# Will this change to a Trainium2 kernel pass its check?

The kernel runs 4 model parts in a row (deberta, fastc, griffin, zamba) on the 8 cores of one Trainium2 chip. It is written with Tile and Bass and kept as a source tree under src/, which a build step joins into one file. The check builds it, runs it in the instruction-level simulator with the race detector on, and compares the outputs with a reference. The source before the change passes.

## The change

~~~diff
--- a/src/common/heads.py
+++ b/src/common/heads.py
@@ -13,7 +13,7 @@
         m, at = h // 2, E * (h % 2)
         for half in range(2):
             r = slice(4 * half, 4 * half + 4)
-            mm = nc.tensor.matmul(psum(h)[:, r, :], lhsT=qT[at : at + E, m, :], rhs=keys[at : at + E, m, r, :], start=True, stop=True)
+            mm = nc.tensor.matmul(psum(h)[:, r, :], lhsT=qT[at : at + E, m, :], rhs=keys[at : at + E, r, m, :], start=True, stop=True)
         mm.then_inc(k.scored, 1)
     def maximum(h):
         top = st[0:T, h : h + 1]
--- a/src/deberta/plan.py
+++ b/src/deberta/plan.py
@@ -1,7 +1,7 @@
 from src.common.arena import BF, F32, GA, GB, LAST, WORK
 from src.deberta.config import C, D, FF, OWN, T
 def place(k):
-    k.place_all(GA, [("keys", (128, C, 8, OWN), BF), ("values", (128, C, D), BF)])
+    k.place_all(GA, [("keys", (128, 8, C, OWN), BF), ("values", (128, C, D), BF)])
     k.place_all(GB, [(f"pos{j}", (128, 3, D), BF) for j in range(4)] + [(n, (1, D), BF) for n in ("row_bo", "row_bdown", "row_gm", "row_bm")])
     k.place_all(LAST, [("stat", (128, 64), F32), ("y0", (128, D), BF), ("vrows", (128, 128), BF), ("vrows1", (128, 128), BF), ("vrows2", (128, 128), BF)])
     end = k.place_all(WORK, OWN_TENSORS)
--- a/src/fastc/plan.py
+++ b/src/fastc/plan.py
@@ -3,7 +3,7 @@
 def place(k):
     k.place_all(LAST + 2560, [("rope", (128, 4, T), F32), ("rot", (128, 128), BF), ("fropein", (128, 2, 32), BF), ("frope4", (128, 2, 4, 32), BF)])
     k.place("f_rows", (128, 2, D), BF, LAST + 5248)
-    k.place_all(GB, [("f_keys", (128, C, 8, OWN), BF), ("f_values", (128, BLOCKS, D), BF), ("f_diag", (128, TAPS * C, 128), BF)])
+    k.place_all(GB, [("f_keys", (128, 8, C, OWN), BF), ("f_values", (128, BLOCKS, D), BF), ("f_diag", (128, TAPS * C, 128), BF)])
     k.place("y1", (128, D), BF, LAST + 256)
     end = k.place_all(WORK, OWN_TENSORS)
     assert end <= LAST, end - WORK
--- a/src/griffin/inproj.py
+++ b/src/griffin/inproj.py
@@ -3,6 +3,7 @@
 from src.griffin.load import column, in_views
 ALU = mybir.AluOpType
 ACT = mybir.ActivationFunctionType
+PIECES = (((0, 2, 0, PART), (2, 1, 0, 64)), ((2, 1, 64, PART), (3, 2, 0, PART), (5, 1, 0, 32)))
 BANKS = ((0, 1, 4, 5, 2), (3, 6, 7, 4, 5))
 def begin(k, n):
     p, a, v, g = n
@@ -11,10 +12,14 @@
     k.nc.tensor.wait_ge(k.pool, g + 2)
     return p, a, v, g + 2
 def project(k, w, bank, count, t):
-    ps = k.bank(bank)[0:count, 0:M]
-    for c in range(4):
-        h = k["g_h"][:, c, :, :].rearrange("p r t -> p (r t)")[:, t * M : t * M + M]
-        mm = k.nc.tensor.matmul(ps, lhsT=w[:, c, :], rhs=h, start=c == 0, stop=c == 3)
+    ps, at = k.bank(bank)[0:count, 0:M], 0
+    for core, some, lo, hi in PIECES[t]:
+        h = k["g_h"][:, core : core + some, :, lo:hi]
+        width = some * (hi - lo)
+        for c in range(4):
+            out = ps[:, at : at + width].rearrange("p (r t) -> p r t", r=some)
+            mm = k.nc.tensor.matmul(out, lhsT=w[:, c, :], rhs=h[:, :, c, :], start=c == 0, stop=c == 3)
+        at += width
     mm.then_inc(k.pe, 1)
     return ps
 def branches(k, n, t, ws, done):
--- a/src/griffin/plan.py
+++ b/src/griffin/plan.py
@@ -2,7 +2,7 @@
 from src.griffin.config import A, B, CH, FF, FIRST, GU, KC, M, N, PART, TAPS, UD
 def place(k):
     branches = lambda kind, t: [(f"g_{kind}a{t}", (128, 8, M), BF), (f"g_{kind}b{t}", (128, 2, M), BF)]
-    k.place_all(GA, [("g_h", (128, 4, 8, PART), BF), *branches("s", 0), *branches("s", 1), ("g_x1", (128, 8, PART), BF)])
+    k.place_all(GA, [("g_h", (128, 8, 4, PART), BF), *branches("s", 0), *branches("s", 1), ("g_x1", (128, 8, PART), BF)])
     k.place_all(GB, [*branches("u", 0), *branches("u", 1)])
     k.place_all(GB, [t for i in range(2) for t in ((f"g_x2{i}", (128, 8, M), BF), (f"g_ss8{i}", (8, M), F32))])
     k.place_all(GB + 10240, [(f"g_hid0{m}", (128, 8, M), BF) for m in range(3)])
@@ -11,9 +11,10 @@
     assert top <= LAST, top - WORK
     end = k.place_all(WORK, OWN_TENSORS)
     assert end <= WORK + 31744, end - WORK
+    k.place("g_x2T1", (128, M), F32, LAST + 2560)
     k.place_all(LAST - 2048, [t for i in range(2) for t in ((f"y2T{i}", (128, M), BF), (f"y2rows{i}", (128, 2, 128), BF))])
 HALVES = [t for i in range(2) for t in ((f"g_uca{i}", (128, M), BF), (f"g_ucb{i}", (128, M), BF), (f"g_gsa{i}", (128, M), BF), (f"g_gsb{i}", (128, M), BF))]
-HALVES += [t for i in range(2) for t in ((f"g_x2T{i}", (128, M), F32), (f"g_x2b{i}", (128, M), BF), (f"g_ssrow{i}", (1, M), F32), (f"g_rs{i}", (128, M), F32))]
+HALVES += [t for i in range(2) for t in ((f"g_x2b{i}", (128, M), BF), (f"g_ssrow{i}", (1, M), F32), (f"g_rs{i}", (128, M), F32))]
 HALVES += [(f"g_hid{i}{m}own", (128, M), BF) for i in range(2) for m in range(3)]
 OWN_TENSORS = [
     ("g_upa", (128, N + 4), BF),
@@ -23,6 +24,7 @@
     *[(f"g_{x}{t}", (128, M), F32) for x in ("keep", "ti", "root") for t in "ab"],
     ("g_traila", (128, N), F32),
     ("g_trailb", (128, N), F32),
+    ("g_x2T0", (128, M), F32),
     ("g_sq", (128, M), BF),
     ("g_gate", (128, M), F32),
     ("g_gel", (128, M), F32),
--- a/src/schedule.py
+++ b/src/schedule.py
@@ -65,7 +65,7 @@
         n = d_qkv.values(k, n, ws, done)
         f_load.load_small(k, done)
         close(k, done, n, "ident twice rev ones ones32 half cols0 stat x16 xT qT vrows vrows2 w0 w1 w2 banks0 banks1 banks2 banks3")
-    gather(k, k["keys"][:], k["keys_own"][:], "R p m t -> S p m R t")
+    gather(k, k["keys"][:], k["keys_own"][:], "R p m t -> S p R m t")
     gather(k, k["values"][:], k["values_own"][0:96, :], "R (c i) f -> S (R i) c f", c=6)
     with section(k, "d_main") as done:
         nc.sync.wait_ge(k.scored, 1)
@@ -100,7 +100,7 @@
         names = " cols2 g_c g_diaga g_diagb z_heads z_headf z_eps z_skip z_tri z_diag ident twice ones half stat w0 w1 w2 w3 w4 w5"
         close(k, done, n, f_plan.FIRST_PART + names + " banks0 banks1 banks2 banks3")
     hold(k, past_deberta)
-    keys = send(k, k["f_keys"][:], k["f_keys_own"][:], "R p m t -> S p m R t")
+    keys = send(k, k["f_keys"][:], k["f_keys_own"][:], "R p m t -> S p R m t")
     values = send(k, k["f_values"][:], k["f_values_own"][0:96, :], "R (c i) f -> S (R i) c f", c=6)
     receive(k, keys)
     receive(k, values, hold=True)
@@ -131,7 +131,7 @@
         n = g_handover.prepare(k, n, done)
         names = " cols2 ident twice ones half stat w0 w2 w3 w7 w8 w9 w10 w11 banks0 banks1 banks2 banks3"
         close(k, done, n, f_plan.REST + names)
-    gather(k, k["g_h"][:], k["g_hs"][:], "R p c t -> S p c R t")
+    gather(k, k["g_h"][:], k["g_hs"][:], "R p c t -> S p R c t")
     scatter(k, k["g_x1"][:], k["g_xs"][:], "R p S t -> S p R t")
 def griffin(k, ws):
     nc, halves, start = k.nc, range(2), (0, 0, 0, 0)
@@ -141,6 +141,10 @@
         n = g_inproj.begin(k, n)
         for t in halves:
             n = g_inproj.branches(k, n, t, ws, done)
+        nc.sync.wait_ge(k.pe, 1)
+        z_loads = z_plan.loads(k)
+        for i in range(3, 5):
+            ws.load(28 + i, z_loads[i], done)
         close(k, done, n, "g_h g_upa g_upb g_diaga g_diagb g_sidea g_sideb w0 w5 w6 banks0 banks1 banks2 banks3")
         n = z_fold.fold_in(k, n, ws, (*z_fold.PG, *z_fold.DT))
         close(k, done, n, "cols2 w4 z_wdt")
@@ -151,10 +155,6 @@
         for t in halves:
             n = g_gates.gates(k, n if t else start, t, ws)
             n = g_gates.recur(k, n, t, done)
-        nc.sync.wait_ge(k.pe, 4)
-        z_loads = z_plan.loads(k)
-        for i in range(3, 5):
-            ws.load(28 + i, z_loads[i], done)
         names = " ".join(f"g_{x}{tile}{t}" for x in ("u", "uc") for tile in "ab" for t in halves)
         close(k, done, n, f"{names} {tiles('keep')} {tiles('ti')} {tiles('root')} {tiles('trail')} {tiles('side')} w1 g_c banks0 banks1 banks2")
     for t in halves:
@@ -174,24 +174,27 @@
             n = g_mlp.row_scales(k, n if t else start, t)
             for m in range(3):
                 n = g_mlp.hidden(k, n, t, m, ws, done)
-        nc.sync.wait_ge(k.pe, 8)
+        close(k, done, n, "g_x20 g_x21 g_ss80 g_ss81 g_rs0 g_rs1 g_gate g_gel g_c ones32 w2 w3 banks0 banks1 banks2 banks3")
+    hid = lambda t: [send(k, k[f"g_hid{t}{m}"][:], k[f"g_hid{t}{m}own"][:], "R p t -> S p R t") for m in range(3)]
+    for ticket in hid(0):
+        receive(k, ticket)
+    with section(k, "g_down0") as done:
+        n = g_mlp.down(k, start, 0, ws, done)
+        nc.scalar.preload_act_table_set("natural_log_exp_and_others")
+        close(k, done, n, "g_hid00 g_hid01 g_hid02 g_x2T0 ident w3 banks2 banks3")
+    receive(k, send(k, k["z_x"][:], k["y2T0"][:], "R p t -> S p R t"), hold=True)
+    for ticket in hid(1):
+        receive(k, ticket)
+    rows = lambda t: send(k, k["y2all"][256 * t : 256 * t + 256, :], k[f"y2rows{t}"][:], "R p j f -> S (j p) (R f)")
+    receive(k, rows(0))
+    gather(k, k["y1all"][:, :], k["y1"][4:100, :], "R p f -> S (R p) f")
+    return rows
+def zamba(k, ws, rows):
+    nc, z_loads = k.nc, z_plan.loads(k)
+    with section(k, "z_mix") as done:
+        nc.sync.wait_ge(k.pe, 1)
         for i in range(5, 7):
             ws.load(28 + i, z_loads[i], done)
-        close(k, done, n, "g_x20 g_x21 g_ss80 g_ss81 g_rs0 g_rs1 g_gate g_gel g_c ones32 w2 w3 banks0 banks1 banks2 banks3")
-    for t in halves:
-        for m in range(3):
-            gather(k, k[f"g_hid{t}{m}"][:], k[f"g_hid{t}{m}own"][:], "R p t -> S p R t")
-    with section(k, "g_down") as done:
-        for t in halves:
-            n = g_mlp.down(k, n if t else start, t, ws, done)
-        nc.scalar.preload_act_table_set("natural_log_exp_and_others")
-        names = " ".join(f"g_hid{t}{m}" for t in halves for m in range(3))
-        close(k, done, n, names + " g_x2T0 g_x2T1 ident w3 banks2 banks3")
-    receive(k, send(k, k["z_x"][:], k["y2T0"][:], "R p t -> S p R t"), hold=True)
-    return [send(k, k["y1all"][:, :], k["y1"][4:100, :], "R p f -> S (R p) f")] + [send(k, k["y2all"][256 * t : 256 * t + 256, :], k[f"y2rows{t}"][:], "R p j f -> S (j p) (R f)") for t in halves]
-def zamba(k, ws, rows):
-    with section(k, "z_mix") as done:
-        k.nc.sync.wait_ge(k.pe, 4)
         n = z_inproj.project(k, (0, 0, 0, 0), ws)
         n = z_ssd.mix(k, n, done)
         names = "z_x z_sq z_rs z_gate z_tmp z_up z_val z_put z_get z_link z_fade z_m z_ssown z_s z_diag z_tri z_skip z_headf z_eps z_wdt ones"
@@ -199,12 +202,16 @@
     for i in range(2):
         gather(k, k[f"z_v{i}"][:], k[f"z_own{i}"][:], "R p h t -> S p R h t")
     gather(k, k["z_ss"][:], k["z_ssown"][:], "R p i -> S p R i")
-    for ticket in rows:
-        receive(k, ticket)
     mine = k["y2all"][0:256, bass.ds((k.pid_sp % 4) * 256, 256)].rearrange("(j p) n -> p j n", p=128)
-    k.nc.sync.dma_start(out=k["z_res"][:], in_=mine)
-    for i in range(3):
-        store(k, i)
+    nc.sync.dma_start(out=k["z_res"][:], in_=mine)
+    for i in range(2):
+        store(k, i, slice(0, 768))
+    store(k, 2, slice(0, 256))
+    with section(k, "g_down1") as done:
+        n = g_mlp.down(k, (0, 0, 0, 0), 1, ws, done)
+        close(k, done, n, "g_hid10 g_hid11 g_hid12 g_x2T1 ident w3 banks2 banks3")
+    receive(k, rows(1))
+    store(k, 2, slice(256, 512))
     with section(k, "z_out") as done:
         n = z_fold.fold_out(k, (0, 0, 0, 0), ws)
         n = z_outproj.project(k, n, ws, done)
@@ -212,9 +219,9 @@
     for j in range(2):
         gather(k, k[f"y3all{j}"][:], k[f"y3{j}"][:], "R p n -> S p R n")
         out = k.outs[3][128 * j : 128 * j + 128, :].rearrange("p (r n) -> p r n", n=256)
-        (k.nc.sync, k.nc.scalar)[j].dma_start(out=out, in_=k[f"y3all{j}"][:])
-def store(k, i):
+        (nc.sync, nc.scalar)[j].dma_start(out=out, in_=k[f"y3all{j}"][:])
+def store(k, i, rows):
     half = k.outs[i].shape[1] // 2
     for f in (slice(0, half), slice(half, 2 * half)):
-        k.nc.sync.dma_start(out=k.outs[i][:, f], in_=k[f"y{i}all"][:, f])
+        k.nc.sync.dma_start(out=k.outs[i][rows, f], in_=k[f"y{i}all"][rows, f])
 
~~~

## Review

The diff moves g_x2T0 and g_x2T1 in src/griffin/plan.py, g_x2T1 to the fixed offset LAST + 2560, and delays the second down projection past the zamba mix. Which lines in src/ place, write and read g_x2T, g_hid, y2T, y2rows and z_x, and what else is placed by an offset from LAST?

~~~text
$ grep -rnE 'g_x2T|g_hid|y2T|y2rows|"z_x"|LAST|y2all|y1all' src
src/griffin/mlp.py:37:    own = k[f"g_hid{t}{m}own"][:]
src/griffin/mlp.py:46:            mm = nc.tensor.matmul(ps, lhsT=w[:, 3 * r + m, :], rhs=k[f"g_hid{t}{m}"][:, r, :], start=m == r == 0, stop=m == 2 and r == 7)
src/griffin/mlp.py:48:    y2T, rows = k[f"y2T{t}"], k.bank16(4 + t)[:, 0:M]
src/griffin/mlp.py:50:    nc.vector.tensor_tensor(out=y2T[:], in0=ps, in1=k[f"g_x2T{t}"][:], op=ALU.add).then_inc(k.dve, 1)
src/griffin/mlp.py:53:        mm = nc.tensor.transpose(rows[:, j * 128 : j * 128 + 128], y2T[:, j * 128 : j * 128 + 128], k["ident"][:])
src/griffin/mlp.py:56:    nc.scalar.copy(out=k[f"y2rows{t}"][:], in_=rows.rearrange("p (j f) -> p j f", f=128)).then_inc(k.act, 1)
src/griffin/mlp.py:57:    done[(k.act, a + 1)] = [k[f"y2rows{t}"][:]]
src/griffin/mlp.py:58:    done.setdefault((k.dve, v + 1), []).append(y2T[:])
src/griffin/mlp.py:59:    done.setdefault((k.pe, p + 2), []).append(y2T[:])
src/griffin/plan.py:1:from src.common.arena import BF, F32, GA, GB, LAST, WORK
src/griffin/plan.py:8:    k.place_all(GB + 10240, [(f"g_hid0{m}", (128, 8, M), BF) for m in range(3)])
src/griffin/plan.py:9:    k.place_all(GA, [(f"g_hid1{m}", (128, 8, M), BF) for m in range(3)])
src/griffin/plan.py:11:    assert top <= LAST, top - WORK
src/griffin/plan.py:14:    k.place_all(LAST - 2048, [t for i in range(2) for t in ((f"y2T{i}", (128, M), BF), (f"y2rows{i}", (128, 2, 128), BF))])
src/griffin/plan.py:16:HALVES += [t for i in range(2) for t in ((f"g_x2T{i}", (128, M), F32), (f"g_x2b{i}", (128, M), BF), (f"g_ssrow{i}", (1, M), F32), (f"g_rs{i}", (128, M), F32))]
src/griffin/plan.py:17:HALVES += [(f"g_hid{i}{m}own", (128, M), BF) for i in range(2) for m in range(3)]
src/griffin/outproj.py:17:    for name in ("g_x2b", "g_x2T"):
src/deberta/plan.py:1:from src.common.arena import BF, F32, GA, GB, LAST, WORK
src/deberta/plan.py:6:    k.place_all(LAST, [("stat", (128, 64), F32), ("y0", (128, D), BF), ("vrows", (128, 128), BF), ("vrows1", (128, 128), BF), ("vrows2", (128, 128), BF)])
src/deberta/plan.py:8:    assert end <= LAST, end - WORK
src/schedule.py:36:LANDING += [*(f"g_hid{t}{m}" for t in range(2) for m in range(3)), "z_x", "z_v0", "z_v1", "z_ss", "y3all0", "y3all1"]
src/schedule.py:48:    with exchange.open_exchange(k, [k[n] for n in (*LANDING, "y0all", "y1all", "y2all")]):
src/schedule.py:166:        close(k, done, n, "g_sa0 g_sb0 g_sa1 g_sb1 g_x1 g_x2T0 g_x2T1 g_sq ones w0 banks0 banks3")
src/schedule.py:183:            gather(k, k[f"g_hid{t}{m}"][:], k[f"g_hid{t}{m}own"][:], "R p t -> S p R t")
src/schedule.py:188:        names = " ".join(f"g_hid{t}{m}" for t in halves for m in range(3))
src/schedule.py:189:        close(k, done, n, names + " g_x2T0 g_x2T1 ident w3 banks2 banks3")
src/schedule.py:190:    receive(k, send(k, k["z_x"][:], k["y2T0"][:], "R p t -> S p R t"), hold=True)
src/schedule.py:191:    return [send(k, k["y1all"][:, :], k["y1"][4:100, :], "R p f -> S (R p) f")] + [send(k, k["y2all"][256 * t : 256 * t + 256, :], k[f"y2rows{t}"][:], "R p j f -> S (j p) (R f)") for t in halves]
src/schedule.py:204:    mine = k["y2all"][0:256, bass.ds((k.pid_sp % 4) * 256, 256)].rearrange("(j p) n -> p j n", p=128)
src/common/arena.py:12:LAST = WORK + 41312
src/fastc/plan.py:1:from src.common.arena import BF, F32, GB, LAST, WORK
src/fastc/plan.py:4:    k.place_all(LAST + 2560, [("rope", (128, 4, T), F32), ("rot", (128, 128), BF), ("fropein", (128, 2, 32), BF), ("frope4", (128, 2, 4, 32), BF)])
src/fastc/plan.py:5:    k.place("f_rows", (128, 2, D), BF, LAST + 5248)
src/fastc/plan.py:7:    k.place("y1", (128, D), BF, LAST + 256)
src/fastc/plan.py:9:    assert end <= LAST, end - WORK
src/zamba/inproj.py:12:        mm = nc.tensor.matmul(ps, lhsT=lhsT, rhs=k["z_x"][:, c, :], start=c == 0, stop=c == 7)
src/zamba/inproj.py:18:        k.nc.scalar.activation(out=k["z_sq"][:, f, :], in_=k["z_x"][:, f, :], func=ACT.Square).then_inc(k.act, 1)
src/zamba/inproj.py:49:            mm = nc.tensor.matmul(dt[:, i, :], lhsT=k["z_x"][:, c, 128 * i : 128 * i + 128], rhs=k["z_wdt"][:, c, :], start=c == 0, stop=c == 7)
src/zamba/plan.py:2:from src.common.arena import BF, F32, GA, GB, LAST, WORK
src/zamba/plan.py:5:    k.place_all(LAST + 5248 + 2048, [("z_wdt", (128, 16, H), BF), ("z_heads", (128, 3, H), BF)])
(41 lines in all)
~~~

The grep answered part of it: src/griffin/plan.py:8-9 puts g_hid0 at GB + 10240 and g_hid1 at GA, lines 14-16 place y2T, y2rows and g_x2T, and src/zamba/plan.py:5 also builds on LAST; the list was cut at 40 of 41 lines. Where does src/zamba/plan.py lay its tiles, which are live while g_hid1, g_x2T1 and y2T1 now wait for the delayed down projection?

~~~text
$ cat -n src/zamba/plan.py | sed -n '1,60p'
1	from concourse import bass
2	from src.common.arena import BF, F32, GA, GB, LAST, WORK
3	from src.zamba.config import CH, E, H, N, OWN, TAPS, TILES
4	def place(k):
5	    k.place_all(LAST + 5248 + 2048, [("z_wdt", (128, 16, H), BF), ("z_heads", (128, 3, H), BF)])
6	    k.place_all(GA + 12288, [("z_x", (128, 8, N), BF)])
7	    k.place_all(GB, [("z_v0", (128, 8, 2, N), BF), ("z_v1", (128, 8, 2, N), BF), ("z_ss", (128, 8, 2), F32)])
8	    k.place("y3all0", (128, 8, OWN), BF, GA + 12288)
9	    k.place("y3all1", (128, 8, OWN), BF, GB + 18432)
10	    k.place("z_diag", (128, TAPS * TILES, 128), BF, GA + 18432)
11	    k.place("z_tri", (128, 2, N), F32, WORK + 31744)
12	    k.place_all(WORK + 37952, [("z_skip", (128, H, E), BF), ("z_headf", (128, 3, H), F32), ("z_eps", (128, 2), F32)])
13	    end = k.place_all(WORK, OWN_TENSORS)
14	    assert end <= WORK + 28736, end - WORK
15	    k.place("z_m", (128, H, 384), BF, WORK)
16	OWN_TENSORS = [
17	    ("z_sq", (128, 8, N), BF),
18	    ("z_rs", (128, N), F32),
19	    ("z_gate", (128, H, N), BF),
20	    ("z_tmp", (128, H, N), F32),
21	    ("z_up", (128, TILES, N + 4), BF),
22	    ("z_val", (128, 2, CH), BF),
23	    ("z_put", (128, N), BF),
24	    ("z_get", (128, N), BF),
25	    ("z_link", (128, 384), F32),
26	    ("z_fade", (128, 2, 384), F32),
27	    ("z_own0", (128, 2, N), BF),
28	    ("z_own1", (128, 2, N), BF),
29	    ("z_ssown", (128, 2), F32),
30	    ("z_s", (128, 96), F32),
31	    ("y30", (128, OWN), BF),
32	    ("y31", (128, OWN), BF),
33	    ("z_res", (128, 2, OWN), BF),
34	]
35	def group_columns(pid):
36	    return 4096 + (pid // 4) * 128, 4352 + (pid // 4) * 128
37	def loads(k):
38	    w = lambda n: k.ins["zamba_w_" + n]
39	    pid = k.pid_sp
40	    out = [[("", i * 16 * 128, 128, w("u")[:, bass.ds(at, 128)]) for i, at in enumerate(group_columns(pid))]]
41	    u, z = w("u")[:, bass.ds(pid * CH, CH)], w("z")[:, :]
42	    out += [[("", 0, CH, a[1024 * j : 1024 * j + 1024, :])] for a in (u, z) for j in range(2)]
43	    return out + [[("", 0, OWN, w("o")[2048 * j : 2048 * j + 2048, :])] for j in range(2)]
~~~

The same grep showed src/griffin/plan.py lines 1 to 17 in part, with place_all on GB + 10240, GA and LAST - 2048. What are the full list and the order of OWN_TENSORS there, into which the diff inserts g_x2T0, and which tiles end up at the same bytes as g_x2T0?

~~~text
$ cat -n src/griffin/plan.py | sed -n '1,50p'
1	from src.common.arena import BF, F32, GA, GB, LAST, WORK
2	from src.griffin.config import A, B, CH, FF, FIRST, GU, KC, M, N, PART, TAPS, UD
3	def place(k):
4	    branches = lambda kind, t: [(f"g_{kind}a{t}", (128, 8, M), BF), (f"g_{kind}b{t}", (128, 2, M), BF)]
5	    k.place_all(GA, [("g_h", (128, 4, 8, PART), BF), *branches("s", 0), *branches("s", 1), ("g_x1", (128, 8, PART), BF)])
6	    k.place_all(GB, [*branches("u", 0), *branches("u", 1)])
7	    k.place_all(GB, [t for i in range(2) for t in ((f"g_x2{i}", (128, 8, M), BF), (f"g_ss8{i}", (8, M), F32))])
8	    k.place_all(GB + 10240, [(f"g_hid0{m}", (128, 8, M), BF) for m in range(3)])
9	    k.place_all(GA, [(f"g_hid1{m}", (128, 8, M), BF) for m in range(3)])
10	    top = k.place_all(WORK + 34304, [("g_diaga", (128, TAPS, A), BF), ("g_diagb", (128, TAPS, B), BF), ("g_hs", (128, 4, PART), BF), ("g_xs", (128, 8, PART), BF), ("g_c", (128, 16), F32)])
11	    assert top <= LAST, top - WORK
12	    end = k.place_all(WORK, OWN_TENSORS)
13	    assert end <= WORK + 31744, end - WORK
14	    k.place_all(LAST - 2048, [t for i in range(2) for t in ((f"y2T{i}", (128, M), BF), (f"y2rows{i}", (128, 2, 128), BF))])
15	HALVES = [t for i in range(2) for t in ((f"g_uca{i}", (128, M), BF), (f"g_ucb{i}", (128, M), BF), (f"g_gsa{i}", (128, M), BF), (f"g_gsb{i}", (128, M), BF))]
16	HALVES += [t for i in range(2) for t in ((f"g_x2T{i}", (128, M), F32), (f"g_x2b{i}", (128, M), BF), (f"g_ssrow{i}", (1, M), F32), (f"g_rs{i}", (128, M), F32))]
17	HALVES += [(f"g_hid{i}{m}own", (128, M), BF) for i in range(2) for m in range(3)]
18	OWN_TENSORS = [
19	    ("g_upa", (128, N + 4), BF),
20	    ("g_upb", (128, N + 4), BF),
21	    ("g_sidea", (128, N), BF),
22	    ("g_sideb", (128, N), BF),
23	    *[(f"g_{x}{t}", (128, M), F32) for x in ("keep", "ti", "root") for t in "ab"],
24	    ("g_traila", (128, N), F32),
25	    ("g_trailb", (128, N), F32),
26	    ("g_sq", (128, M), BF),
27	    ("g_gate", (128, M), F32),
28	    ("g_gel", (128, M), F32),
29	    *HALVES,
30	]
31	def channel_rows(at, w, pitch):
32	    by_core = w.rearrange("(r a) n -> r a n", a=CH)
33	    out = [("a", at, pitch, by_core[:, 0:A, :])]
34	    return out + [("b", at + (8 + i) * pitch, pitch, by_core[:, A + 16 * i : A + 16 * i + 16, :]) for i in range(2)]
35	def loads(ins):
36	    w = lambda n: ins["griffin_w_" + n][:, :]
37	    out = [[("", 0, A, w("u")[:, 0:A]), ("", 8 * A, A, w("y")[:, 0:A]), ("", 16 * A, 2 * B, w("u")[:, A:CH]), ("", 16 * A + B, 2 * B, w("y")[:, A:CH])]]
38	    r, i = w("r"), w("i")
39	    at = 2 * KC * A
40	    out += [channel_rows(0, r[:, 0:A], A) + channel_rows(KC * A, i[:, 0:A], A) + channel_rows(at, r[:, A:CH], 2 * B) + channel_rows(at + B, i[:, A:CH], 2 * B)]
41	    out[0] += channel_rows(AT_O, w("o"), 128)
42	    out += [[("", 0, FF, w("mgate")), ("", 8 * FF, FF, w("mup")[0:512, :])], [("", 0, FF, w("mup")[512:1024, :]), ("", 4 * FF, 128, w("mdown"))]]
43	    return out
44	AT_O = 16 * A + 16 * B
45	def part(ws, load, at, blocks, width):
46	    return ws.slots[(FIRST + load) % len(ws.slots)][:, at : at + blocks * width].rearrange("p (c n) -> p c n", n=width)
47	def gate(ws, c):
48	    return part(ws, GU, 0, 8, FF)[:, c, :]
49	def up(ws, c):
50	    return part(ws, GU, 8 * FF, 4, FF)[:, c, :] if c < 4 else part(ws, UD, 0, 4, FF)[:, c - 4, :]
~~~

The two reads showed g_hid1 at GA with z_x at GA + 12288 and z_diag at GA + 18432; the diff puts g_x2T0 ahead of g_sq in OWN_TENSORS under WORK, where zamba also lays z_sq onward and z_m at WORK. The diff changes src/schedule.py at lines 68 and 103 and from line 134 on: in what order do sections close tiles, tickets get sent and received, and weight slots get loaded around griffin and zamba?

~~~text
$ cat -n src/schedule.py | sed -n '134,213p'
134	    gather(k, k["g_h"][:], k["g_hs"][:], "R p c t -> S p c R t")
135	    scatter(k, k["g_x1"][:], k["g_xs"][:], "R p S t -> S p R t")
136	def griffin(k, ws):
137	    nc, halves, start = k.nc, range(2), (0, 0, 0, 0)
138	    tiles = lambda x: " ".join(f"g_{x}{t}" for t in "ab")
139	    with section(k, "g_in") as done:
140	        n = z_fold.fold_in(k, start, ws, z_fold.U)
141	        n = g_inproj.begin(k, n)
142	        for t in halves:
143	            n = g_inproj.branches(k, n, t, ws, done)
144	        close(k, done, n, "g_h g_upa g_upb g_diaga g_diagb g_sidea g_sideb w0 w5 w6 banks0 banks1 banks2 banks3")
145	        n = z_fold.fold_in(k, n, ws, (*z_fold.PG, *z_fold.DT))
146	        close(k, done, n, "cols2 w4 z_wdt")
147	    for t in halves:
148	        gather(k, k[f"g_ub{t}"][:], k[f"g_ucb{t}"][0:32, :], "R (b i) t -> S (R i) b t", b=2)
149	        gather(k, k[f"g_ua{t}"][:], k[f"g_uca{t}"][:], "R p t -> S p R t")
150	    with section(k, "g_recur") as done:
151	        for t in halves:
152	            n = g_gates.gates(k, n if t else start, t, ws)
153	            n = g_gates.recur(k, n, t, done)
154	        nc.sync.wait_ge(k.pe, 4)
155	        z_loads = z_plan.loads(k)
156	        for i in range(3, 5):
157	            ws.load(28 + i, z_loads[i], done)
158	        names = " ".join(f"g_{x}{tile}{t}" for x in ("u", "uc") for tile in "ab" for t in halves)
159	        close(k, done, n, f"{names} {tiles('keep')} {tiles('ti')} {tiles('root')} {tiles('trail')} {tiles('side')} w1 g_c banks0 banks1 banks2")
160	    for t in halves:
161	        gather(k, k[f"g_sb{t}"][:], k[f"g_gsb{t}"][0:32, :], "R (b i) t -> S (R i) b t", b=2)
162	        gather(k, k[f"g_sa{t}"][:], k[f"g_gsa{t}"][:], "R p t -> S p R t")
163	    with section(k, "g_out") as done:
164	        for t in halves:
165	            n = g_outproj.project(k, n if t else start, t, ws, done)
166	        close(k, done, n, "g_sa0 g_sb0 g_sa1 g_sb1 g_x1 g_x2T0 g_x2T1 g_sq ones w0 banks0 banks3")
167	        n = z_fold.fold_in(k, n, ws, z_fold.Z)
168	        close(k, done, n, "cols2 w7 w8")
169	    for t in halves:
170	        gather(k, k[f"g_x2{t}"][:], k[f"g_x2b{t}"][:], "R p t -> S p R t")
171	        gather(k, k[f"g_ss8{t}"][:], k[f"g_ssrow{t}"][:], "R p t -> S (R p) t")
172	    with section(k, "g_mlp") as done:
173	        for t in halves:
174	            n = g_mlp.row_scales(k, n if t else start, t)
175	            for m in range(3):
176	                n = g_mlp.hidden(k, n, t, m, ws, done)
177	        nc.sync.wait_ge(k.pe, 8)
178	        for i in range(5, 7):
179	            ws.load(28 + i, z_loads[i], done)
180	        close(k, done, n, "g_x20 g_x21 g_ss80 g_ss81 g_rs0 g_rs1 g_gate g_gel g_c ones32 w2 w3 banks0 banks1 banks2 banks3")
181	    for t in halves:
182	        for m in range(3):
183	            gather(k, k[f"g_hid{t}{m}"][:], k[f"g_hid{t}{m}own"][:], "R p t -> S p R t")
184	    with section(k, "g_down") as done:
185	        for t in halves:
186	            n = g_mlp.down(k, n if t else start, t, ws, done)
187	        nc.scalar.preload_act_table_set("natural_log_exp_and_others")
188	        names = " ".join(f"g_hid{t}{m}" for t in halves for m in range(3))
189	        close(k, done, n, names + " g_x2T0 g_x2T1 ident w3 banks2 banks3")
190	    receive(k, send(k, k["z_x"][:], k["y2T0"][:], "R p t -> S p R t"), hold=True)
191	    return [send(k, k["y1all"][:, :], k["y1"][4:100, :], "R p f -> S (R p) f")] + [send(k, k["y2all"][256 * t : 256 * t + 256, :], k[f"y2rows{t}"][:], "R p j f -> S (j p) (R f)") for t in halves]
192	def zamba(k, ws, rows):
193	    with section(k, "z_mix") as done:
194	        k.nc.sync.wait_ge(k.pe, 4)
195	        n = z_inproj.project(k, (0, 0, 0, 0), ws)
196	        n = z_ssd.mix(k, n, done)
197	        names = "z_x z_sq z_rs z_gate z_tmp z_up z_val z_put z_get z_link z_fade z_m z_ssown z_s z_diag z_tri z_skip z_headf z_eps z_wdt ones"
198	        close(k, done, n, names + " w4 w5 w7 banks0 banks1 banks2 banks3")
199	    for i in range(2):
200	        gather(k, k[f"z_v{i}"][:], k[f"z_own{i}"][:], "R p h t -> S p R h t")
201	    gather(k, k["z_ss"][:], k["z_ssown"][:], "R p i -> S p R i")
202	    for ticket in rows:
203	        receive(k, ticket)
204	    mine = k["y2all"][0:256, bass.ds((k.pid_sp % 4) * 256, 256)].rearrange("(j p) n -> p j n", p=128)
205	    k.nc.sync.dma_start(out=k["z_res"][:], in_=mine)
206	    for i in range(3):
207	        store(k, i)
208	    with section(k, "z_out") as done:
209	        n = z_fold.fold_out(k, (0, 0, 0, 0), ws)
210	        n = z_outproj.project(k, n, ws, done)
211	        close(k, done, n, "z_v0 z_v1 z_ss z_s z_res half cols2 w9 w10 banks0 banks1")
212	    for j in range(2):
213	        gather(k, k[f"y3all{j}"][:], k[f"y3{j}"][:], "R p n -> S p R n")
~~~

The grep listed src/griffin/mlp.py:46-59 as the lines that read g_hid and g_x2T and write y2T and y2rows, and the diff now runs that down projection twice from a zero start, the second time after the zamba mix. Which banks, semaphore counts, waits and engines does it use, and which slot holds its weights?

~~~text
$ cat -n src/griffin/mlp.py | sed -n '1,62p'
1	from concourse import mybir
2	from src.griffin.config import D, FF, M, UD
3	from src.griffin.plan import gate, part, up
4	ALU = mybir.AluOpType
5	ACT = mybir.ActivationFunctionType
6	def row_scales(k, n, t):
7	    p, a, v, g = n
8	    nc, rs, ps = k.nc, k[f"g_rs{t}"][:], k.bank(6 + t)[:, 0:M]
9	    nc.scalar.preload_act_table_set("natural_log_exp_and_others")
10	    nc.tensor.matmul(ps, lhsT=k["ones32"][0:8, :], rhs=k[f"g_ss8{t}"][:], start=True, stop=True).then_inc(k.pe, 1)
11	    nc.scalar.wait_ge(k.pe, p + 1)
12	    nc.scalar.activation(out=rs, in_=ps, func=ACT.Ln, scale=1.0 / D, bias=k["g_c"][:, 8:9]).then_inc(k.act, 1)
13	    nc.scalar.wait_ge(k.act, a + 1)
14	    nc.scalar.activation(out=rs, in_=rs, func=ACT.Exp, scale=-0.5).then_inc(k.act, 1)
15	    nc.scalar.preload_act_table(ACT.Gelu_apprx_tanh)
16	    nc.vector.wait_ge(k.act, a + 2)
17	    return p + 1, a + 2, v, g
18	def hidden(k, n, t, m, ws, done):
19	    p, a, v, g = n
20	    nc, at, rs = k.nc, 2 * m, k[f"g_rs{t}"][:]
21	    ps = [k.bank(at + j)[:, 0:M] for j in range(2)]
22	    if t:
23	        nc.tensor.wait_ge(k.dve, v - 6)
24	    for j, w in enumerate((gate, up)):
25	        for c in range(8):
26	            mm = nc.tensor.matmul(ps[j], lhsT=w(ws, c)[:, m * 128 : m * 128 + 128], rhs=k[f"g_x2{t}"][:, c, :], start=c == 0, stop=c == 7)
27	        mm.then_inc(k.pe, 1)
28	    nc.vector.wait_ge(k.pe, p + 1)
29	    nc.vector.wait_ge(k.dve, v)
30	    nc.vector.tensor_tensor(out=k["g_gate"][:], in0=ps[0], in1=rs, op=ALU.mult).then_inc(k.dve, 1)
31	    nc.scalar.wait_ge(k.dve, v + 1)
32	    nc.scalar.activation(out=k["g_gel"][:], in_=k["g_gate"][:], func=ACT.Gelu_apprx_tanh).then_inc(k.act, 1)
33	    nc.vector.wait_ge(k.act, a + 1)
34	    nc.vector.tensor_tensor(out=k["g_gate"][:], in0=k["g_gel"][:], in1=rs, op=ALU.mult).then_inc(k.dve, 1)
35	    nc.vector.wait_ge(k.dve, v + 2)
36	    nc.vector.wait_ge(k.pe, p + 2)
37	    own = k[f"g_hid{t}{m}own"][:]
38	    nc.vector.tensor_tensor(out=own, in0=k["g_gate"][:], in1=ps[1], op=ALU.mult).then_inc(k.dve, 1)
39	    done[(k.dve, v + 3)] = [own]
40	    return p + 2, a + 1, v + 3, g
41	def down(k, n, t, ws, done):
42	    p, a, v, g = n
43	    nc, w, ps = k.nc, part(ws, UD, 4 * FF, 24, 128), k.bank(6 + t)[:, 0:M]
44	    for m in range(3):
45	        for r in range(8):
46	            mm = nc.tensor.matmul(ps, lhsT=w[:, 3 * r + m, :], rhs=k[f"g_hid{t}{m}"][:, r, :], start=m == r == 0, stop=m == 2 and r == 7)
47	    mm.then_inc(k.pe, 1)
48	    y2T, rows = k[f"y2T{t}"], k.bank16(4 + t)[:, 0:M]
49	    nc.vector.wait_ge(k.pe, p + 1)
50	    nc.vector.tensor_tensor(out=y2T[:], in0=ps, in1=k[f"g_x2T{t}"][:], op=ALU.add).then_inc(k.dve, 1)
51	    nc.tensor.wait_ge(k.dve, v + 1)
52	    for j in range(2):
53	        mm = nc.tensor.transpose(rows[:, j * 128 : j * 128 + 128], y2T[:, j * 128 : j * 128 + 128], k["ident"][:])
54	    mm.then_inc(k.pe, 1)
55	    nc.scalar.wait_ge(k.pe, p + 2)
56	    nc.scalar.copy(out=k[f"y2rows{t}"][:], in_=rows.rearrange("p (j f) -> p j f", f=128)).then_inc(k.act, 1)
57	    done[(k.act, a + 1)] = [k[f"y2rows{t}"][:]]
58	    done.setdefault((k.dve, v + 1), []).append(y2T[:])
59	    done.setdefault((k.pe, p + 2), []).append(y2T[:])
60	    return p + 2, a + 1, v + 1, g
~~~

The schedule showed the old order, with w9 and w10 loaded in g_mlp after k.pe reached 8, w7 and w8 in g_recur after k.pe 4; src/griffin/mlp.py has down on bank 6 + t plus bank16 4 + t. Where are section, close, hold, send, receive, gather, scatter, place, place_all, load, bank and bank16 defined, and which files define slots, semaphores and queues?

~~~text
$ grep -rnE '^ *(def|class) |^[A-Z_0-9]+ *=' src/common
src/common/norm.py:2:ALU = mybir.AluOpType
src/common/norm.py:3:ACT = mybir.ActivationFunctionType
src/common/norm.py:4:def one_row(k, row, T):
src/common/norm.py:7:def begin_rows(k, out, res, row, eye):
src/common/norm.py:11:def begin_turned(k, out, xT, row):
src/common/norm.py:16:def stats(k, n, parts, first):
src/common/norm.py:22:def deviation(k, n, parts, rows, eps):
src/common/norm.py:32:def center(k, n, norm, x, rows, width):
src/common/norm.py:45:def scale_turned(k, n, out, rows, chunks, gain, bias):
src/common/norm.py:56:def spread(k, n, out, row, bank):
src/common/norm.py:67:def finish_rows(k, n, out, x, tmp, gain, bias, parts):
src/common/section.py:3:def section(k, name):
src/common/section.py:7:def close(k, done, n, names):
src/common/arena.py:2:BF = mybir.dt.bfloat16
src/common/arena.py:3:F32 = mybir.dt.float32
src/common/arena.py:4:U8 = mybir.dt.uint8
src/common/arena.py:5:SLOT = 9216
src/common/arena.py:6:SLOTS = 12
src/common/arena.py:7:RING = 0
src/common/arena.py:8:CONST = RING + SLOT * SLOTS
src/common/arena.py:9:GA = CONST + 4096
src/common/arena.py:10:GB = GA + 24576
src/common/arena.py:11:WORK = GB + 24576
src/common/arena.py:12:LAST = WORK + 41312
src/common/arena.py:13:END = WORK + 48896
src/common/arena.py:14:class Kit:
src/common/arena.py:15:    def __init__(self, tc, ins, outs, stack):
src/common/arena.py:25:    def place(self, name, shape, dtype, offset):
src/common/arena.py:33:    def place_all(self, start, table):
src/common/arena.py:41:    def __getitem__(self, name):
src/common/arena.py:43:    def bank(self, i):
src/common/arena.py:45:    def bank16(self, i):
src/common/stream.py:2:class Stream:
src/common/stream.py:3:    def __init__(self, k):
src/common/stream.py:7:    def view(self, i, chunks, width):
src/common/stream.py:9:    def load(self, i, parts, done, before=0):
src/common/mlp.py:1:def up(k, n, b, blocks, chunks, weights, xT, hid, func, bias, T):
src/common/mlp.py:16:def down(k, n, b, blocks, weights, hid, begin, bank, halves, T):
src/common/consts.py:3:def place_consts(k):
src/common/consts.py:20:def build_consts(k):
(66 lines in all)
~~~

The listings of src/schedule.py and src/griffin/mlp.py gave the order of sections and the body of down, yet not how a section closes or what send and receive wait for. Do lines 1 to 60 of src/schedule.py, with LANDING at line 36 and open_exchange at line 48, show the imports, the order of landing areas and the tiles opened for the whole kernel?

~~~text
$ cat -n src/schedule.py | sed -n '1,60p'
1	from concourse import bass
2	from src.common import exchange
3	from src.common.arena import BF, Kit
4	from src.common.consts import build_consts, place_consts
5	from src.common.exchange import gather, hold, receive, scatter, send, signal
6	from src.common.section import close, section
7	from src.common.stream import Stream
8	from src.common.vectors import load_rows
9	from src.deberta import attention as d_attention
10	from src.deberta import ffn as d_ffn
11	from src.deberta import load as d_load
12	from src.deberta import plan as d_plan
13	from src.deberta import qkv as d_qkv
14	from src.fastc import attention as f_attention
15	from src.fastc import conv as f_conv
16	from src.fastc import ffn as f_ffn
17	from src.fastc import finish as f_finish
18	from src.fastc import load as f_load
19	from src.fastc import plan as f_plan
20	from src.fastc import qkv as f_qkv
21	from src.fastc.config import F1DOWN, F1UP, F2DOWN, F2UP
22	from src.griffin import gates as g_gates
23	from src.griffin import handover as g_handover
24	from src.griffin import inproj as g_inproj
25	from src.griffin import load as g_load
26	from src.griffin import mlp as g_mlp
27	from src.griffin import outproj as g_outproj
28	from src.griffin import plan as g_plan
29	from src.zamba import fold as z_fold
30	from src.zamba import inproj as z_inproj
31	from src.zamba import load as z_load
32	from src.zamba import outproj as z_outproj
33	from src.zamba import plan as z_plan
34	from src.zamba import ssd as z_ssd
35	LANDING = ["keys", "values", "f_keys", "f_values", "g_h", "g_x1", *(f"g_{x}{t}{i}" for x in "us" for t in "ab" for i in range(2)), "g_x20", "g_x21", "g_ss80", "g_ss81"]
36	LANDING += [*(f"g_hid{t}{m}" for t in range(2) for m in range(3)), "z_x", "z_v0", "z_v1", "z_ss", "y3all0", "y3all1"]
37	def run(tc, ins, outs, stack):
38	    k = Kit(tc, ins, outs, stack)
39	    place_consts(k)
40	    ws = Stream(k)
41	    d_plan.place(k)
42	    f_plan.place(k)
43	    g_plan.place(k)
44	    z_plan.place(k)
45	    for i in range(3):
46	        k.t[f"y{i}all"] = k.nc.dram_tensor(f"y{i}all", list(outs[i].shape), BF)
47	    stack.enter_context(tc.manual_schedule())
48	    with exchange.open_exchange(k, [k[n] for n in (*LANDING, "y0all", "y1all", "y2all")]):
49	        fastc(k, ws, deberta(k, ws))
50	        zamba(k, ws, griffin(k, ws))
51	def deberta(k, ws):
52	    nc, loads = k.nc, d_plan.loads(k.ins)
53	    with section(k, "d_keys") as done:
54	        ws.load(0, loads[0], done)
55	        ws.load(1, loads[1], done)
56	        k.pid_act, k.pid_sp = nc.scalar.partition_id(), nc.sync.partition_id()
57	        d_load.load_rows(k, done)
58	        d_load.load_bias(k, 0)
59	        done[(k.got[4], 48)] = [k["pos0"][:]]
60	        ws.load(2, loads[2], done)
~~~

LANDING at src/schedule.py:35-36 lists g_hid00 to g_hid12 before z_x, and src/common/arena.py sets LAST at WORK + 41312, END at WORK + 48896, SLOTS at 12. Hazards: the landing order z_x before hid(1), counts reused by overlapping tickets, w9 and w10, g_x2T bytes, bank 7. What do send, receive and hold in src/common/exchange.py wait for and count?

~~~text
$ cat -n src/common/exchange.py | sed -n '1,80p'
1	from contextlib import contextmanager
2	ALL = [list(range(8))]
3	TRANSFERS = 40
4	@contextmanager
5	def open_exchange(k, landing):
6	    with k.tc.collective(replica_groups=ALL, shared_outs=[t[:] for t in landing], sems=TRANSFERS) as cc:
7	        k.cc, k.sent = cc, 0
8	        yield
9	def next_sem(k):
10	    k.sent += 1
11	    return k.cc.sems[k.sent - 1]
12	def send(k, dst, src, pattern, **sizes):
13	    sem = next_sem(k)
14	    return sem, k.cc.remote_dma_broadcast_einops(dst, src, remote_sem=sem, repeat=pattern, sizes=sizes or None), dst
15	def receive(k, ticket, hold=False):
16	    sem, n, dst = ticket
17	    k.cc.wait_inc(sem, n, acquire=[dst], block_collective=hold)
18	def signal(k, release):
19	    sem = next_sem(k)
20	    return sem, k.cc.remote_sem_update_broadcast(sem, release=[t[:] for t in release]).ins.remote_sem_inc()
21	def hold(k, ticket):
22	    k.cc.wait_inc(*ticket, block_collective=True)
23	def gather(k, dst, src, pattern, **sizes):
24	    receive(k, send(k, dst, src, pattern, **sizes))
25	def scatter(k, dst, src, pattern):
26	    sem = next_sem(k)
27	    n = k.cc.remote_dma_broadcast_einops(dst, src, remote_sem=sem, rearrange=pattern)
28	    k.cc.wait_inc(sem, n, acquire=[dst])
~~~

src/common/exchange.py:9-16 gives each send its own semaphore from a list of 40, so no ticket shares a count with another; receive names dst in acquire=, and hold passes block_collective=True. What do section and close in src/common/section.py do with the done table, the tile names and the running counts, when g_down1 reuses w3, ident and banks2-3 after g_down0 closed them?

~~~text
$ cat -n src/common/section.py | sed -n '1,40p'
1	from contextlib import contextmanager
2	@contextmanager
3	def section(k, name):
4	    done = {}
5	    with k.tc.tile_critical(name=name, done=done):
6	        yield done
7	def close(k, done, n, names):
8	    tensors = [k[name] for name in names.split()]
9	    for sem, count in zip((k.pe, k.act, k.dve, k.pool), n):
10	        if count:
11	            done.setdefault((sem, count), []).extend(t[:] for t in tensors)
~~~

src/common/section.py:7-11 shows close binds each listed tensor to the counts of k.pe, k.act, k.dve and k.pool passed to it, leaving out those that are zero; w3 and ident, which down reads, get such counts too. The diff moves ws.load for slots 7 and 8 into g_in and 9 and 10 into z_mix: which semaphore and count does load use, and on which queue?

~~~text
$ cat -n src/common/stream.py | sed -n '1,40p'
1	from src.common.arena import BF, RING, SLOT, SLOTS
2	class Stream:
3	    def __init__(self, k):
4	        self.k = k
5	        self.sem = [k.tc.alloc_semaphore(f"weights{i}") for i in range(SLOTS)]
6	        self.slots = [k.place(f"w{i}", (128, SLOT // 2), BF, RING + SLOT * i) for i in range(SLOTS)]
7	    def view(self, i, chunks, width):
8	        return self.slots[i % SLOTS][:, 0 : chunks * width].rearrange("p (c n) -> p c n", n=width)
9	    def load(self, i, parts, done, before=0):
10	        nc, sem, slot, count = self.k.nc, self.sem[i % SLOTS], self.slots[i % SLOTS], before
11	        for kind, at, pitch, src in parts:
12	            if kind == "b":
13	                pieces = [(slot[:, at : at + src.shape[2]], src)]
14	            else:
15	                src = src.rearrange("c p n -> p c n") if kind == "a" else src.rearrange("(c p) n -> p c n", p=128)
16	                start = at // pitch * pitch
17	                dst = slot[:, start : start + src.shape[1] * pitch].rearrange("p (c n) -> p c n", n=pitch)
18	                pieces = [(dst[:, :, at - start : at - start + src.shape[2]], src)]
19	            for out, piece in pieces:
20	                nc.sync.dma_start(out=out, in_=piece).then_inc(sem, 16)
21	                count += 16
22	        done.pop((sem, before), None)
23	        done[(sem, count)] = [slot[:]]
24	        return count
~~~

src/common/stream.py:5-23 gives each slot its own semaphore and loads by nc.sync. Two questions remain from the diff: who else indexes keys, f_keys or g_h with the old axis order, and which close lists carry rope, rot, fropein and frope4, the tiles of src/fastc/plan.py:4, of which rope starts at LAST + 2560, where g_x2T1 now starts?

~~~text
$ grep -rnE '\bkeys\b|f_keys"|"g_h"|frope|\brope\b|\brot\b|^PART|^N, |^M, |PART =' src
src/griffin/config.py:13:PART = 96
src/griffin/inproj.py:16:        h = k["g_h"][:, c, :, :].rearrange("p r t -> p (r t)")[:, t * M : t * M + M]
src/griffin/plan.py:5:    k.place_all(GA, [("g_h", (128, 4, 8, PART), BF), *branches("s", 0), *branches("s", 1), ("g_x1", (128, 8, PART), BF)])
src/deberta/plan.py:4:    k.place_all(GA, [("keys", (128, C, 8, OWN), BF), ("values", (128, C, D), BF)])
src/deberta/plan.py:30:MAIN = "x16 qT s0 s1 p0 p1 pt0 pt1 mix mixT norm x1T wide_gm wide_bm row_gm row_bm row_bo row_bdown hidT keys values pos0 pos1 pos2 pos3 y0"
src/deberta/attention.py:17:    heads.attend(k, 0, H, k["keys"], k["values"], k["qT"], pair("p"), pair("pt"), pair("s"), pos, T, between)
src/deberta/qkv.py:32:def keys(k, n, ws, done):
src/schedule.py:35:LANDING = ["keys", "values", "f_keys", "f_values", "g_h", "g_x1", *(f"g_{x}{t}{i}" for x in "us" for t in "ab" for i in range(2)), "g_x20", "g_x21", "g_ss80", "g_ss81"]
src/schedule.py:63:        n = d_qkv.keys(k, n, ws, done)
src/schedule.py:68:    gather(k, k["keys"][:], k["keys_own"][:], "R p m t -> S p m R t")
src/schedule.py:103:    keys = send(k, k["f_keys"][:], k["f_keys_own"][:], "R p m t -> S p m R t")
src/schedule.py:105:    receive(k, keys)
src/schedule.py:134:    gather(k, k["g_h"][:], k["g_hs"][:], "R p c t -> S p c R t")
src/common/heads.py:7:def attend(k, q, heads, keys, values, qT, p, pt, neg, pos, T, between):
src/common/heads.py:16:            mm = nc.tensor.matmul(psum(h)[:, r, :], lhsT=qT[at : at + E, m, :], rhs=keys[at : at + E, m, r, :], start=True, stop=True)
src/fastc/plan.py:4:    k.place_all(LAST + 2560, [("rope", (128, 4, T), F32), ("rot", (128, 128), BF), ("fropein", (128, 2, 32), BF), ("frope4", (128, 2, 4, 32), BF)])
src/fastc/plan.py:6:    k.place_all(GB, [("f_keys", (128, C, 8, OWN), BF), ("f_values", (128, BLOCKS, D), BF), ("f_diag", (128, TAPS * C, 128), BF)])
src/fastc/plan.py:34:PREPARED = "vrows1 vrows2 fropein frope4 cols1 cols2 rope rot"
src/fastc/plan.py:35:FIRST_PART = "y0 fx fnorm fhT fhid fraw ft1 ft2 f_qT f_diag f_rows cols1 rope rot"
src/fastc/attention.py:14:    heads.attend(k, BEFORE, H, k["f_keys"], k["f_values"], k["f_qT"], pair("f_p"), pair("f_pt"), None, None, T, between)
src/fastc/load.py:25:            load(k["fropein"][at : at + n, i, :], k.ins["fastc_" + name][bass.ds(first, n), :])
src/fastc/load.py:26:    done[(k.got[2], SMALL)] = [k[name][:] for name in ("vrows1", "f_rows", "edge", "fropein")]
src/fastc/load.py:30:    nc.vector.tensor_copy(out=k["frope4"][0:T], in_=k["fropein"][0:T].unsqueeze(2).to_broadcast([T, 2, 4, 32])).then_inc(k.dve, 1)
src/fastc/load.py:35:        four = k["frope4"][0:T, i, :, :].rearrange("t j f -> t (j f)")
src/fastc/load.py:46:        nc.vector.tensor_scalar(out=k["rope"][:, i, :], in0=table, scalar1=0.125, scalar2=None, op0=ALU.mult).then_inc(k.dve, 1)
src/fastc/load.py:47:        nc.vector.tensor_copy(out=k["rope"][:, 2 + i, :], in_=table).then_inc(k.dve, 1)
src/fastc/load.py:49:        nc.vector.tensor_scalar(out=k["rot"][:, b : b + 32], in0=ident[:, b + 32 : b + 64], scalar1=-1.0, scalar2=None, op0=ALU.mult).then_inc(k.dve, 1)
src/fastc/load.py:50:        nc.vector.tensor_copy(out=k["rot"][:, b + 32 : b + 64], in_=ident[:, b : b + 32]).then_inc(k.dve, 1)
src/fastc/qkv.py:14:    raw, rot = k["fraw"][:, i, :, :], k.bank(1)[:, 0 : C * T].rearrange("p (m t) -> p m t", t=T)
src/fastc/qkv.py:19:        mm = nc.tensor.matmul(rot[:, m, :], lhsT=k["rot"][:], rhs=raw[:, m, :], start=True, stop=True)
src/fastc/qkv.py:21:    table = lambda j: k["rope"][:, 2 * i + j, lo : lo + width].unsqueeze(1).to_broadcast([128, C, width])
src/fastc/qkv.py:26:    nc.vector.tensor_tensor(out=t2, in0=rot[:, :, lo : lo + width], in1=table(1), op=ALU.mult).then_inc(k.dve, 1)
src/fastc/qkv.py:34:    keys = project(k, wq[:, C : 2 * C, :], 0)
src/fastc/qkv.py:41:    rotate(k, 1, keys, k["f_keys_own"][:], EDGE, OWN, p + 1, p + 3, v)
src/zamba/ssd.py:5:PARTS = ((0, N), (N, 128))
~~~

The grep showed keys indexed at src/common/heads.py:16, g_h at src/griffin/inproj.py:16, PART = 96, and rope and rot listed in FIRST_PART; PREPARED lists vrows1, vrows2 and fropein among others. For the shortened sync wait in z_mix and for the zamba tiles against y2T1 and g_hid1own: which lines of src/zamba move data on sync, use other semaphores, write tiles early, or set sizes?

~~~text
$ grep -rnE 'sync|dma|got\[|\.sem|memset|gpsimd|^[A-Z, ]+ = [0-9A-Z(]|k\.bank\(|ident|z_put|z_get' src/zamba
src/zamba/config.py:1:N = 256
src/zamba/config.py:2:D = 2048
src/zamba/config.py:3:F = 1024
src/zamba/config.py:4:H = 4
src/zamba/config.py:5:E = 128
src/zamba/config.py:6:CH = H * E
src/zamba/config.py:7:TAPS = 4
src/zamba/config.py:8:OWN = 256
src/zamba/config.py:9:EPS = 1e-5
src/zamba/config.py:10:FIRST = 28
src/zamba/config.py:11:WPG, WU, WZ, WO = 0, 1, 3, 5
src/zamba/config.py:12:TILES = 6
src/zamba/inproj.py:6:    nc, ps = k.nc, k.bank(bank)[:, 0:N]
src/zamba/inproj.py:21:    nc, s, ps = k.nc, k["z_s"], k.bank(7)
src/zamba/inproj.py:46:    dt = k.bank(6)[:, 0 : 2 * H].rearrange("p (i h) -> p i h", h=H)
src/zamba/inproj.py:57:    nc, ps = k.nc, k.bank(4 + i)[:, 0:N]
src/zamba/inproj.py:64:    nc, ps = k.nc, k.bank(4 + i)
src/zamba/inproj.py:77:    nc.gpsimd.memset(k["z_up"][:, :, 0:3], 0.0).then_inc(k.pool, 1)
src/zamba/inproj.py:93:    for i, name in enumerate(("z_put", "z_get")):
src/zamba/inproj.py:106:    link, run = k.bank(6)[:, 0:384], k.bank(7)[:, 0 : 2 * H]
src/zamba/inproj.py:108:    nc.tensor.matmul(link[:, 0:N], lhsT=k["z_put"][:, 0:128], rhs=k["z_get"][:], start=True, stop=True)
src/zamba/inproj.py:109:    nc.tensor.matmul(link[:, N:384], lhsT=k["z_put"][:, 128:256], rhs=k["z_get"][:, 128:256], start=True, stop=True).then_inc(k.pe, 1)
src/zamba/plan.py:23:    ("z_put", (128, N), BF),
src/zamba/plan.py:24:    ("z_get", (128, N), BF),
src/zamba/outproj.py:10:    nc.gpsimd.wait_ge(k.dve, v + 2)
src/zamba/outproj.py:11:    nc.gpsimd.tensor_tensor(out=s[:, 44:46], in0=s[:, 42:44], in1=k["half"][:, 0:2], op=ALU.pow).then_inc(k.pool, 1)
src/zamba/outproj.py:20:                    mm = nc.tensor.matmul(k.bank(2 * i)[:, 0:OWN], lhsT=lhsT, rhs=w, start=half == r == h == 0, stop=half == h == 1 and r == 7)
src/zamba/outproj.py:26:        nc.vector.scalar_tensor_tensor(out=k[f"y3{i}"][:], in0=k.bank(2 * i)[:, 0:OWN], scalar=s[:, 44 + i : 45 + i], in1=k["z_res"][:, i, :], op0=ALU.mult, op1=ALU.add).then_inc(k.dve, 1)
src/zamba/ssd.py:5:PARTS = ((0, N), (N, 128))
src/zamba/ssd.py:6:RUN, OUT = (1, 2, 4, 6), (3, 5, 7, 8)
src/zamba/ssd.py:7:GAP, WEIGHT, GATED = (2, 4, 8, 13), (6, 10, 15, 18), (11, 16, 19, 20)
src/zamba/ssd.py:17:            mm = nc.tensor.matmul(k.bank(2 + h % 2)[:, 0:N], lhsT=da, rhs=k["z_tri"][:, i, :], start=i == 0, stop=i == 1)
src/zamba/ssd.py:23:            out, src = k["z_fade"][:, h % 2, lo : lo + width], k.bank(2 + h % 2)[:, N - width : N]
src/zamba/ssd.py:33:        out, m, skip = k.bank(6 + h % 2)[:, 0:N], k["z_m"][:, h, :], k["z_skip"][:, h, :]
src/zamba/ssd.py:42:        nc.vector.tensor_tensor(out=own(h), in0=k.bank(6 + h % 2)[:, 0:N], in1=k["z_gate"][:, h, :], op=ALU.mult).then_inc(k.dve, 1)
src/zamba/ssd.py:66:    col = k.bank(4)[:, 0:2]
src/zamba/load.py:17:    load = lambda out, src: k.nc.sync.dma_start(out=out, in_=src).then_inc(sem, 16)
src/zamba/load.py:25:    nc.vector.memset(k["z_eps"][:, 0:1], 1e-5).then_inc(k.dve, 1)
src/zamba/load.py:30:        nc.vector.tensor_scalar(out=k["z_skip"][:, h, :], in0=k["ident"][:], scalar1=headf[:, 2, h : h + 1], scalar2=None, op0=ALU.mult).then_inc(k.dve, 1)
src/zamba/load.py:33:    nc.vector.memset(k["z_eps"][:, 1:2], 0.0).then_inc(k.dve, 1)
(44 lines in all)
~~~

The zamba lines showed no DMA on sync inside src/zamba/inproj.py or ssd.py among those printed, sizes H 4, E 128, TILES 6, OWN 256, and no z tile written before z_mix at the bytes of g_x2T; the output was cut at 40 of 44 lines. Does the changed kernel build, stay free of races and match the reference?

## Verdict

1. The change swaps axes of keys, f_keys and g_h, splits down in two around z_mix, and loads w7-w10 at other points.
2. Axes: heads.py:16 and griffin/inproj.py:16 are the indexing sites printed, and both change. With PART 96, PIECES gives 2*96+64 = 256 and 32+2*96+32 = 256 columns, the old split.
3. Memory, the risk that weighs most: g_x2T1 must outlive z_mix. It takes LAST+2560 to LAST+3584; z_wdt starts at LAST+7296, and rope, which starts at the same offset, is closed with FIRST_PART. The zamba table is asserted to end by WORK+28736. g_hid1 (3*4096 = 12288 bytes from GA) ends where z_x starts. z_skip, z_headf and z_eps are laid from WORK+37952 and hold 1024, 48 and 8 bytes per partition; y2T0 starts at WORK+39264.
4. Weights: w3 holds mdown; the moved loads fill slots 7, 8, 9 and 10 (31 to 34 modulo 12), each with its own semaphore (stream.py:5), and the close after g_handover.prepare in src/schedule.py names these slots.
5. Transfers: each send has its own semaphore (exchange.py:9-14). z_x follows g_down0, which ends the reads of g_hid0 before z_v lands on GB; z_res reads y2all rows 0-255, received by rows(0).
6. Banks: g_down1 uses 7 and bank16(5), closed as banks2 and banks3.
7. Open: tile_critical itself and griffin/outproj.py were not read; likely harmless.

Forecast: passes.

## The check

~~~text
tile_stack_deberta_fastc_griffin_zamba.py: 40 modules, 1877 lines
Relative error of output 0 in the simulator: 3.781e-03
Relative error of output 1 in the simulator: 5.708e-03
Relative error of output 2 in the simulator: 8.386e-03
Relative error of output 3 in the simulator: 9.517e-03
1 passed
~~~

## What the pass rests on

The check passed with relative errors from 3.781e-03 to 9.517e-03 on the four outputs. Of the choices read, the place of g_x2T1 outside the zamba working tiles seems to carry the most, since g_down1 reads it after z_mix. How does Kit.place in src/common/arena.py turn an offset into a tensor, and does it refuse an overlap?

~~~text
$ cat -n src/common/arena.py | sed -n '14,48p'
14	class Kit:
15	    def __init__(self, tc, ins, outs, stack):
16	        self.tc, self.nc, self.ins, self.outs = tc, tc.nc, ins, outs
17	        self.base = -(-self.nc.sbuf_base // 32) * 32
18	        stack.enter_context(self.nc.sbuf_tensor("arena", [128, END], U8))
19	        self.ps = [self.nc.alloc_psum_tensor(f"banks{i}", [128, 1024], F32) for i in range(4)]
20	        self.t = {f"banks{i}": ps for i, ps in enumerate(self.ps)}
21	        self.pe, self.act, self.dve, self.pool = (tc.alloc_semaphore("count_" + n) for n in ("pe", "act", "dve", "pool"))
22	        for name in ("scored", "topped", "exped", "turned", "copied0", "copied1", "mixed", "upped", "acted"):
23	            setattr(self, name, tc.alloc_semaphore(name))
24	        self.got = [tc.alloc_semaphore(f"got{i}") for i in range(8)]
25	    def place(self, name, shape, dtype, offset):
26	        size = 4 if dtype == F32 else 2
27	        width = size
28	        for n in shape[1:]:
29	            width *= n
30	        assert offset % 32 == 0 and offset + width <= END, (name, offset, width)
31	        self.t[name] = self.nc.alloc_sbuf_tensor_at(name, list(shape), dtype, offset=self.base + offset)
32	        return self.t[name]
33	    def place_all(self, start, table):
34	        for name, shape, dtype in table:
35	            self.place(name, shape, dtype, start)
36	            width = 4 if dtype == F32 else 2
37	            for n in shape[1:]:
38	                width *= n
39	            start += -(-width // 32) * 32
40	        return start
41	    def __getitem__(self, name):
42	        return self.t[name]
43	    def bank(self, i):
44	        return self.ps[i // 2][:, (i % 2) * 512 : (i % 2) * 512 + 512]
45	    def bank16(self, i):
46	        return self.bank(i).bitcast(BF)
~~~

src/common/arena.py:25-32 showed that place asserts alignment and the end of the arena and refuses no overlap, so the offset decides which tiles share bytes with g_x2T1. With g_x2T1 put at WORK instead, over g_upa that g_in closed and under z_sq and z_m, does the check report a read of bytes that another tensor wrote last?

The offset LAST + 2560 keeps g_x2T1 clear of the zamba working tiles, which matters because the residual is written in g_out but added by down at src/griffin/mlp.py:50 in g_down1, after z_mix. At WORK the bytes belong to g_upa, closed in g_in, and then to z_sq and z_m, which z_mix fills. The old order read g_x2T1 before z_mix. Without the offset, the add in g_down1 should find bytes last written through a zamba tensor, so the kernel should fail with a bad read.

~~~diff
--- a/src/griffin/plan.py
+++ b/src/griffin/plan.py
@@ -11,7 +11,7 @@
     assert top <= LAST, top - WORK
     end = k.place_all(WORK, OWN_TENSORS)
     assert end <= WORK + 31744, end - WORK
-    k.place("g_x2T1", (128, M), F32, LAST + 2560)
+    k.place("g_x2T1", (128, M), F32, WORK)
     k.place_all(LAST - 2048, [t for i in range(2) for t in ((f"y2T{i}", (128, M), BF), (f"y2rows{i}", (128, 2, 128), BF))])
 HALVES = [t for i in range(2) for t in ((f"g_uca{i}", (128, M), BF), (f"g_ucb{i}", (128, M), BF), (f"g_gsa{i}", (128, M), BF), (f"g_gsb{i}", (128, M), BF))]
 HALVES += [t for i in range(2) for t in ((f"g_x2b{i}", (128, M), BF), (f"g_ssrow{i}", (1, M), F32), (f"g_rs{i}", (128, M), F32))]
~~~

Bad read: the build succeeds, and the simulator stops at src/griffin/mlp.py:50 in g_down1, where the read of g_x2T1 is potentially conflicting with z_m or z_sq.

~~~text
tile_stack_deberta_fastc_griffin_zamba.py: 40 modules, 1877 lines
E   concourse.bass_interp.WorkerFailure: Worker process crashed during simulation: 4 (exit code 1), 7 (exit code 1), 8 (exit code 1)
E   Worker 4 raised RuntimeError: Attempt to read data for sbuf tensor timed_kernel/g_x2T1_241 (id: 154) accessed memory that's potentially conflicting with
E     - timed_kernel/z_sq_259 (debug: Some(OpDebugInfo(OpDebugInfoData { op_name: None, tensorizer_id: None, filename: Some("tile_stack_deberta_fastc_griffin_zamba.py"), lineno: Some(34), bass_funcname: Some("common_arena__Kit.place"), kernel_name: Some("test_tile_stack_deberta_fastc_griffin_zamba:timed_kernel"), 
E    [len(self.mem_ids) = 189]
E   caused by RuntimeError: in instruction I-3414: OpDebugInfo(OpDebugInfoData { op_name: None, tensorizer_id: None, filename: Some("tile_stack_deberta_fastc_griffin_zamba.py"), lineno: Some(1225), bass_funcname: Some("griffin_mlp__down"), kernel_name: Some("test_tile_stack_deberta_fastc_griffin_zamba:timed_kernel"), 
E   (The other workers' errors are in this exception's `raised`, and on stderr.)
1 failed
~~~

## Why

The changed kernel passed with g_x2T1 at LAST + 2560 in src/griffin/plan.py. The add of g_x2T1 at src/griffin/mlp.py:50 now runs in g_down1, after z_mix, and z_mix writes z_sq, which starts at WORK. Moving g_x2T1 alone to WORK made the check fail: in griffin_mlp__down, a read of g_x2T1 met bytes potentially conflicting with z_sq. That run bears out the placement; the runs do not isolate the moved weight loads, the new axis orders or the order of the transfers.

In these runs, g_x2T1 held where no zamba tensor wrote its bytes between its write and the add in down, as in the source before, where that add preceded z_mix, and failed where z_sq shared those bytes and z_mix came in between.

Read before the verdict: src/zamba/plan.py:1-60, src/griffin/plan.py:1-50, src/schedule.py:134-213, src/griffin/mlp.py:1-62, src/schedule.py:1-60, src/common/exchange.py:1-80, src/common/section.py:1-40, src/common/stream.py:1-40.
